# Will this change to a Trainium2 kernel pass its check?

The kernel runs 3 model parts in a row (internvit, dcn, santa) on the 8 cores of one Trainium2 chip. It is written with Tile and Bass and kept as a source tree under src/, which a build step joins into one file. The check builds it, runs it in the instruction-level simulator with the race detector on, and compares the outputs with a reference. The source before the change passes.

## The change

~~~diff
--- a/src/internvit/enter.py
+++ b/src/internvit/enter.py
@@ -8,6 +8,7 @@
     pp = k.arena.pp
     with k.flows.section("vit_attention") as f:
         k.stream.issue(f, "c0")
+        k.spid = k.nc.sync.partition_id()
         turn, proj = Turn(k, f, v), Project(k, f, v)
         vbank = [pp[2][:, i, :].rearrange("p (b c) -> p b c", b=4) for i in range(2)]
         turn.block(2)
@@ -26,17 +27,17 @@
         proj.inverses([pp[2][:, i, :] for i in range(2)], pp[0][:, 0, :])
         proj.close(1, 0, kbank)
         proj.close(0, 0, qbank)
+        f.pe.wait(proj.spreadable)
+        proj.values(0, vbank[0], xa, 0)
+        proj.values(0, vbank[0], xa, 1)
         f.pe.wait(proj.done[1, 0, 1])
         proj.heads(1, 1, kbank, xb)
         proj.close(1, 1, kbank)
         turned = k.late.turn(f, turn.out[7], pp[3][:, 1, :].bitcast(BF16))
-        f.pe.wait(proj.spreadable)
-        proj.values(0, vbank[0], xa, 0)
+        proj.values(1, vbank[1], xb, 0)
         att.max_unit(f, 0, 0, [proj.done[1, 0, 0], proj.done[0, 0, 0], proj.done[1, 1, 0], proj.columns])
-        proj.values(0, vbank[0], xa, 1)
+        proj.values(1, vbank[1], xb, 1)
         att.max_unit(f, 0, 1, [turned])
-        proj.values(1, vbank[1], xb, 0)
-        proj.values(1, vbank[1], xb, 1)
         att.max_unit(f, 0, 2)
         att.max_unit(f, 0, 3)
         f.pe.wait(proj.done[0, 0, 1])
--- a/src/internvit/ln1.py
+++ b/src/internvit/ln1.py
@@ -11,52 +11,60 @@
     def quarter(i):
         v.loaded.append(f.load(f.sp, k.sems.x[i], v.xs[i][:], x[256 * i : 256 * i + 256, :].rearrange("(p t) c -> p t c", t=2)))
         f.finish(v.loaded[i], v.xs[i])
+    k.nc.scalar.preload_act_table_set(LOG_EXP)
     k.apid = k.nc.scalar.partition_id()
     xl = f.load(f.act, k.sems.own[0], v.xl[:], x[bass.ds(k.apid * P, P), :])
     for i, n in enumerate(("g_a", "b_a")):
         f.load(f.act, k.sems.early, v.gb[:, i, :], ins[cfg.N + n].rearrange("(p j) -> p j", p=P))
     for b, n in enumerate("qkv"):
         e = f.load(f.act, k.sems.early, v.brow[0:1, b, :], ins[cfg.N + "b_" + n].rearrange("(o c) -> o c", o=1))
-    k.nc.scalar.preload_act_table_set(LOG_EXP)
+    issued = f.act.tick(k.nc.scalar.copy(v.mr[:, 2:3], k.c.turn[:]))
+    f.finish(issued, k.c.turn)
     quarter(0)
     weights = [f.load(f.sp, k.sems.w[b], v.wraw[:, b], ins[cfg.N + "w_" + n].rearrange("(p j) c -> p j c", p=P)) for b, n in enumerate("qkv")]
     for mark in weights:
         f.finish(mark, v.wraw)
+    f.sp.wait(issued)
     for i in range(1, 4):
         quarter(i)
     f.finish(k.late.load(f, f.sp, k.sems.late), v.pk1)
-    k.spid = k.nc.sync.partition_id()
-    pairs = x[0:384, :].rearrange("(n t) c -> t n c", t=2)
-    for at, n, rows in ((0, 24, pairs[1]), (24, 24, pairs[0]), (48, 16, x[384:512, :]), (64, 64, x[512:1024, :])):
-        own = f.load(f.sp, k.sems.own[1], v.xo[at : at + n, :], rows[bass.ds(k.spid * n, n), :])
-    f.finish(own, v.xo)
-    return xl, e, weights
+    return xl, e, weights, issued
+def own_rows(k, v):
+    pairs = k.ins[cfg.N + "x"][0:384, :].rearrange("(n t) c -> t n c", t=2)
+    x = k.ins[cfg.N + "x"]
+    with k.flows.section("vit_own") as f:
+        pid = k.nc.gpsimd.partition_id()
+        for at, n, rows in ((0, 24, pairs[1]), (24, 24, pairs[0]), (48, 16, x[384:512, :]), (64, 64, x[512:1024, :])):
+            own = f.load(f.pool, k.sems.own[1], v.xo[at : at + n, :], rows[bass.ds(pid * n, n), :])
+        f.finish(own, v.xo)
 def padding(k, v):
     with k.flows.section("vit_padding") as f:
         f.finish(f.dve.tick(k.nc.vector.memset(v.srall[:], 0.0)), v.srall)
-        f.finish(f.dve.tick(k.nc.vector.memset(v.lift[:], 0.0)), v.lift)
-def statistics(k, v, prepare):
+def statistics(k, v, rows_of_bias, scale_weights):
     nc, c, pp = k.nc, k.c, k.arena.pp
     with k.flows.section("vit_statistics") as f:
-        xl, e, weights = start_loads(k, f, v)
+        xl, e, weights, issued = start_loads(k, f, v)
         zeroed = f.dve.tick(nc.vector.memset(v.bsel[:], 0.0))
+        f.finish(f.dve.tick(nc.vector.memset(v.lift[:], 0.0)), v.lift)
         fixed_parts(k, f, v)
         warm(k, pp[1][:, 0, :], 16)
         turn = Turn(k, f, v)
         f.pe.wait(v.loaded[0])
         turn.block(0)
+        turn.block(1)
+        warm(k, pp[1][:, 0, :], 24)
         f.dve.wait(statistics_of(k, f, v.st6, v.xl, 2, xl))
         m = aggregate(k, f, [v.mr[:, 0:2]], [v.st6[:]])
         f.act.wait(m)
         m = f.act.tick(nc.scalar.activation(v.lnv[:], v.mr[:, 1:2], ACT.Ln, bias=c.eps6[:]))
-        f.act.wait(m)
+        f.act.wait(m, issued)
         nc.scalar.activation(v.mr[:, 1:2], v.lnv[:], ACT.Exp, scale=0.5)
         m = f.act.tick(nc.scalar.activation(v.mr[:, 2:3], v.lnv[:], ACT.Exp, scale=-0.5))
-        turn.block(1)
         f.dve.wait(zeroed, e)
         nc.vector.tensor_copy(v.gain[:], v.gb[:, 0, :])
         bsel = f.dve.tick(nc.vector.tensor_copy(v.bsel[:, :, 3:6], v.gb[:, 1, :].unsqueeze(2).broadcast_to([P, cfg.KB, 3])))
         f.finish(bsel, v.bsel, v.gain, v.gb, v.brow)
+        rows_of_bias(f, bsel, *weights)
         f.dve.wait(m)
         m = f.dve.tick(nc.vector.tensor_copy(v.t9[:, :, 0], v.mr[:]))
         nc.vector.tensor_copy(v.t9[:, :, 2], v.mr[:])
@@ -69,7 +77,7 @@
         m = f.dve.tick(nc.vector.tensor_copy(v.sr[0:ROWS, :], out))
         f.finish(m, v.sr, v.mr, v.t9, v.lnv, v.xl, v.st6, c.eps6, pp[2])
         f.finish(t, c.ident, c.ones, pp[1])
-        prepare(f, bsel, *weights)
+        scale_weights(f, bsel, *weights)
         for b, pair in ((0, pp[0]), (1, pp[3])):
             f.finish(turn.out[b], v.xnT, pair)
 def fixed_parts(k, f, v):
--- a/src/internvit/qkv.py
+++ b/src/internvit/qkv.py
@@ -4,18 +4,22 @@
 from src.common.types import ACT, ALU, P
 def lift_rows(k):
     return k.arena.pp[2][0:ROWS, 1, 0:384]
-def prepare(k, f, v, bsel, *weights):
+def rows_of_bias(k, f, v, bsel, *weights):
     nc, c, out = k.nc, k.c, lift_rows(k)
     f.pe.wait(bsel, *weights)
     for j in range(cfg.KB):
         nc.tensor.matmul(out, v.bsel[:, j, :], v.wraw[:, :, j, :], start=j == 0, stop=False)
     m = f.pe.tick(nc.tensor.matmul(out, c.pos[0:1, :], v.brow[0:1, :, :], start=False, stop=False))
     f.finish(m, v.wraw, v.bsel, v.brow, c.pos, k.arena.pp[2])
+def scale_weights(k, f, v, bsel, *weights):
+    nc = k.nc
     f.act.wait(bsel, *weights)
     f.dve.wait(bsel, *weights)
-    for j in range(4):
-        a = nc.scalar.activation(v.ws[:, :, j, :], v.wraw[:, :, j, :], ACT.Identity, scale=v.gain[:, j : j + 1])
-        d = nc.vector.tensor_scalar(v.ws[:, :, 4 + j, :], v.wraw[:, :, 4 + j, :], v.gain[:, 4 + j : 5 + j], None, ALU.mult)
+    for j in range(cfg.KB):
+        if j < 2:
+            a = nc.scalar.activation(v.ws[:, :, j, :], v.wraw[:, :, j, :], ACT.Identity, scale=v.gain[:, j : j + 1])
+        else:
+            d = nc.vector.tensor_scalar(v.ws[:, :, j, :], v.wraw[:, :, j, :], v.gain[:, j : j + 1], None, ALU.mult)
     for m in (f.act.tick(a), f.dve.tick(d)):
         f.finish(m, v.ws, v.wraw, v.gain)
 class Project:
--- a/src/schedule.py
+++ b/src/schedule.py
@@ -1,4 +1,5 @@
 import concourse.bass as bass
+from src.common import consts
 from src.common.types import P
 from src.dcn import cross0, cross1, finish, weights
 from src.internvit import enter, half_b, ln1, qkv
@@ -15,13 +16,15 @@
     pp, tiles = k.arena.pp, arrivals(v, m, d, s)
     att = Attend(k, v, (pp[0], pp[3]), [pp[2][:, i, :] for i in range(2)], [pp[1][:, i, :] for i in range(2)])
     ln1.padding(k, v)
+    consts.make(k)
     with k.x.line(SEMS, [t[:] for t in tiles]) as line:
         internvit(k, line, v, m, d, s, att)
         dcn(k, line, m, d, s)
         tokens(k, line, m, d, s)
 def internvit(k, line, v, m, d, s, att):
-    ln1.statistics(k, v, lambda f, *ready: qkv.prepare(k, f, v, *ready))
+    ln1.statistics(k, v, lambda f, *ready: qkv.rows_of_bias(k, f, v, *ready), lambda f, *ready: qkv.scale_weights(k, f, v, *ready))
     line.gather((v.srall[0 : ln1.ROWS], v.sr[0 : ln1.ROWS], "R p c -> S p R c"))
+    ln1.own_rows(k, v)
     enter.run(k, v, att)
     enter.to_owners(line, v.mixa, v.gotA)
     line.settle()
--- a/src/setup.py
+++ b/src/setup.py
@@ -1,5 +1,4 @@
 from types import SimpleNamespace
-from src.common import consts
 from src.common.params import Pack
 from src.dcn import config as dcn
 from src.dcn import plan as dplan
@@ -13,7 +12,6 @@
     sem, ins = k.tc.alloc_semaphore, k.ins
     some = lambda name, n: [sem(f"{name}{i}") for i in range(n)]
     k.sems = SimpleNamespace(x=some("x", 4), own=some("own", 2), w=some("w", 3), early=sem("early"), late=sem("late"), tail=sem("tail"), rows=sem("rows"))
-    consts.make(k)
     k.stream.plan(vit.loads(ins) + dcn.loads(ins) + santa.loads(ins), SLOTS)
     place, over = k.arena.place, k.arena.over_slots
     v, m, d, s = place("vit", vplan.ENTER), place("mlp", vplan.MLP), place("dcn", dplan.PLACES), place("santa", splan.PLACES)
~~~

## Review

The diff rewrites start_loads and statistics in src/internvit/ln1.py, moves own rows to a gpsimd section and splits prepare into rows_of_bias and scale_weights. This look reads the file around those hunks: which waits, finishes and PSUM tiles stand there before the change, and what do turn.block(0) and turn.block(1) touch?

~~~text
$ cat -n src/internvit/ln1.py | sed -n '1,80p'
1	import concourse.bass as bass
2	from src.internvit import config as cfg
3	from src.common.norm import aggregate
4	from src.common.norm import statistics as statistics_of
5	from src.common.pe import warm
6	from src.common.types import ACT, LOG_EXP, P
7	ROWS = 9
8	DVE_COPIES = (3, 5)
9	def start_loads(k, f, v):
10	    ins, x, v.loaded = k.ins, k.ins[cfg.N + "x"], []
11	    def quarter(i):
12	        v.loaded.append(f.load(f.sp, k.sems.x[i], v.xs[i][:], x[256 * i : 256 * i + 256, :].rearrange("(p t) c -> p t c", t=2)))
13	        f.finish(v.loaded[i], v.xs[i])
14	    k.apid = k.nc.scalar.partition_id()
15	    xl = f.load(f.act, k.sems.own[0], v.xl[:], x[bass.ds(k.apid * P, P), :])
16	    for i, n in enumerate(("g_a", "b_a")):
17	        f.load(f.act, k.sems.early, v.gb[:, i, :], ins[cfg.N + n].rearrange("(p j) -> p j", p=P))
18	    for b, n in enumerate("qkv"):
19	        e = f.load(f.act, k.sems.early, v.brow[0:1, b, :], ins[cfg.N + "b_" + n].rearrange("(o c) -> o c", o=1))
20	    k.nc.scalar.preload_act_table_set(LOG_EXP)
21	    quarter(0)
22	    weights = [f.load(f.sp, k.sems.w[b], v.wraw[:, b], ins[cfg.N + "w_" + n].rearrange("(p j) c -> p j c", p=P)) for b, n in enumerate("qkv")]
23	    for mark in weights:
24	        f.finish(mark, v.wraw)
25	    for i in range(1, 4):
26	        quarter(i)
27	    f.finish(k.late.load(f, f.sp, k.sems.late), v.pk1)
28	    k.spid = k.nc.sync.partition_id()
29	    pairs = x[0:384, :].rearrange("(n t) c -> t n c", t=2)
30	    for at, n, rows in ((0, 24, pairs[1]), (24, 24, pairs[0]), (48, 16, x[384:512, :]), (64, 64, x[512:1024, :])):
31	        own = f.load(f.sp, k.sems.own[1], v.xo[at : at + n, :], rows[bass.ds(k.spid * n, n), :])
32	    f.finish(own, v.xo)
33	    return xl, e, weights
34	def padding(k, v):
35	    with k.flows.section("vit_padding") as f:
36	        f.finish(f.dve.tick(k.nc.vector.memset(v.srall[:], 0.0)), v.srall)
37	        f.finish(f.dve.tick(k.nc.vector.memset(v.lift[:], 0.0)), v.lift)
38	def statistics(k, v, prepare):
39	    nc, c, pp = k.nc, k.c, k.arena.pp
40	    with k.flows.section("vit_statistics") as f:
41	        xl, e, weights = start_loads(k, f, v)
42	        zeroed = f.dve.tick(nc.vector.memset(v.bsel[:], 0.0))
43	        fixed_parts(k, f, v)
44	        warm(k, pp[1][:, 0, :], 16)
45	        turn = Turn(k, f, v)
46	        f.pe.wait(v.loaded[0])
47	        turn.block(0)
48	        f.dve.wait(statistics_of(k, f, v.st6, v.xl, 2, xl))
49	        m = aggregate(k, f, [v.mr[:, 0:2]], [v.st6[:]])
50	        f.act.wait(m)
51	        m = f.act.tick(nc.scalar.activation(v.lnv[:], v.mr[:, 1:2], ACT.Ln, bias=c.eps6[:]))
52	        f.act.wait(m)
53	        nc.scalar.activation(v.mr[:, 1:2], v.lnv[:], ACT.Exp, scale=0.5)
54	        m = f.act.tick(nc.scalar.activation(v.mr[:, 2:3], v.lnv[:], ACT.Exp, scale=-0.5))
55	        turn.block(1)
56	        f.dve.wait(zeroed, e)
57	        nc.vector.tensor_copy(v.gain[:], v.gb[:, 0, :])
58	        bsel = f.dve.tick(nc.vector.tensor_copy(v.bsel[:, :, 3:6], v.gb[:, 1, :].unsqueeze(2).broadcast_to([P, cfg.KB, 3])))
59	        f.finish(bsel, v.bsel, v.gain, v.gb, v.brow)
60	        f.dve.wait(m)
61	        m = f.dve.tick(nc.vector.tensor_copy(v.t9[:, :, 0], v.mr[:]))
62	        nc.vector.tensor_copy(v.t9[:, :, 2], v.mr[:])
63	        f.dve.wait(m)
64	        m = f.dve.tick(nc.vector.tensor_sub(v.t9[:, :, 1], v.mr[:], v.t9[:, :, 0]))
65	        f.pe.wait(m)
66	        out = pp[2][0:ROWS, 0, 0:P]
67	        t = f.pe.tick(nc.tensor.matmul(out, v.t9[:].rearrange("p a b -> p (a b)"), c.ident[:], start=True, stop=True))
68	        f.dve.wait(t)
69	        m = f.dve.tick(nc.vector.tensor_copy(v.sr[0:ROWS, :], out))
70	        f.finish(m, v.sr, v.mr, v.t9, v.lnv, v.xl, v.st6, c.eps6, pp[2])
71	        f.finish(t, c.ident, c.ones, pp[1])
72	        prepare(f, bsel, *weights)
73	        for b, pair in ((0, pp[0]), (1, pp[3])):
74	            f.finish(turn.out[b], v.xnT, pair)
75	def fixed_parts(k, f, v):
76	    on_pool = ((v.va[:, 0, :, 64:128], 1.0, ()), (v.va[:, 1, :, 0:64], 1.0, (v.va,)), (v.mneg[:], 0.0, (v.mneg,)))
77	    on_dve = ((v.ka[64:128, :, :], 0.0, ()), (v.ka[64:65, :, :], 1.0, (v.ka,)), (v.qa[64:128, :, :], 0.0, (v.qa,)))
78	    for lane, parts in ((f.pool, on_pool), (f.dve, on_dve)):
79	        for part, value, tensors in parts:
80	            m = lane.tick(lane.eng.memset(part, value))
~~~

Lines 41-74 showed the waits: the two turn.block calls have PE waits v.loaded[0] only, and pp[2] is finished twice (line 70 and in prepare). The class Turn was not in those lines. This look reads on: what do block and the rest of fixed_parts wait on and write, and which banks?

~~~text
$ cat -n src/internvit/ln1.py | sed -n '80,150p'
80	            m = lane.tick(lane.eng.memset(part, value))
81	            lane.wait(m)
82	            f.finish(m, *tensors)
83	class Turn:
84	    def __init__(self, k, f, v):
85	        self.k, self.f, self.v = k, f, v
86	        self.banks = [k.arena.pp[i][:].rearrange("p b (k q) -> p (b k) q", k=4) for i in (0, 3)]
87	        self.turned, self.out = {}, {}
88	    def block(self, b):
89	        f, v, nc, k = self.f, self.v, self.k.nc, self.k
90	        i, t = b // 2, b % 2
91	        at = cfg.HALF * (i // 2) + 256 * t + P * (i % 2)
92	        bank = self.banks[b % 2]
93	        x = v.xs[i][:, t, :].rearrange("p (f j) -> p j f", j=cfg.KB)
94	        f.pe.wait(self.out.get(b - 2))
95	        for j in range(cfg.KB):
96	            ins = nc.tensor.matmul(bank[:, j, :], x[:, j, :], k.c.ident[:], start=True, stop=True)
97	        self.turned[b] = f.pe.tick(ins)
98	        lane, copy = (f.dve, nc.vector.tensor_copy) if b in DVE_COPIES else (f.act, nc.scalar.copy)
99	        lane.wait(self.turned[b])
100	        self.out[b] = lane.tick(copy(v.xnT[:, :, at : at + P], bank))
101	        if t:
102	            f.finish(self.turned[b], v.xs[i])
~~~

The ln1.py hunks use f.load, f.finish, tick and section through k.flows, whose home is likely src/common/flow.py. This look reads it: does finish on a tensor named twice keep both marks, how does wait count semaphores, and what does a section wait for at entry?

~~~text
$ cat -n src/common/flow.py | sed -n '1,80p'
1	from contextlib import contextmanager
2	ENGINES = ("pe", "act", "dve", "pool", "sp")
3	SETS = 3
4	class Lane:
5	    def __init__(self, eng, sem, section):
6	        self.eng, self.sem, self.section, self.n, self.seen = eng, sem, section, 0, {}
7	    def tick(self, ins):
8	        ins.then_inc(self.sem, 1)
9	        self.n += 1
10	        return (self.sem, self.n, self.section)
11	    def wait(self, *marks):
12	        for mark in marks:
13	            if mark is not None and mark[2] == self.section and self.seen.get(id(mark[0]), 0) < mark[1]:
14	                self.seen[id(mark[0])] = mark[1]
15	                self.eng.wait_ge(mark[0], mark[1])
16	class Flow:
17	    def __init__(self, done, lanes, section):
18	        self.done, self.lanes, self.section, self.loads = done, lanes, section, {}
19	        for name, lane in lanes.items():
20	            setattr(self, name, lane)
21	    def load(self, lane, sem, out, in_):
22	        lane.eng.dma_start(out=out, in_=in_).then_inc(sem, 16)
23	        self.loads[sem] = self.loads.get(sem, 0) + 16
24	        return (sem, self.loads[sem], self.section)
25	    def finish(self, mark, *tensors):
26	        self.done.setdefault(mark[:2], []).extend(t[:] for t in tensors)
27	    def end(self, *tensors, lanes=ENGINES):
28	        for name in lanes:
29	            if self.lanes[name].n:
30	                self.finish((self.lanes[name].sem, self.lanes[name].n), *tensors)
31	class Flows:
32	    def __init__(self, tc):
33	        nc = tc.nc
34	        self.tc, self.count = tc, 0
35	        self.engines = dict(pe=nc.tensor, act=nc.scalar, dve=nc.vector, pool=nc.gpsimd, sp=nc.sync)
36	        shared = dict(pool=tc.alloc_semaphore("pool"), sp=None)
37	        self.sems = [shared | {e: tc.alloc_semaphore(f"{e}{i}") for e in ENGINES[:3]} for i in range(SETS)]
38	    @contextmanager
39	    def section(self, name):
40	        sems = self.sems[self.count % SETS]
41	        self.count += 1
42	        done = {}
43	        flow = Flow(done, {e: Lane(self.engines[e], sems[e], self.count) for e in ENGINES}, self.count)
44	        with self.tc.tile_critical(name=name, done=done):
45	            yield flow
46	            for lane in flow.lanes.values():
47	                if lane.n:
48	                    done.setdefault((lane.sem, lane.n), [])
49	            for sem, n in flow.loads.items():
50	                done.setdefault((sem, n), [])
~~~

Lines 88-102 showed that block(b) reads v.xs[b//2] and k.c.ident and copies from pp[0] or pp[3]; flow.py lines 25-26 keep every mark, and lines 37-40 rotate three semaphore sets with one shared pool semaphore. The diff moves consts.make and partition_id. Which lines read k.c, spid, apid, own, xo or open sections?

~~~text
$ grep -rnE 'spid|apid|\.section\(|sems\.own|\bxo\b|consts\.|k\.c\b *=|\bc\.turn|k\.c\.|v\.lift|srall|\.c,' src
src/outputs.py:4:    eng, pid = (k.nc.scalar, k.apid) if what[0] == "2" else (k.nc.sync, k.spid)
src/internvit/norm2.py:35:        self.cm, self.sqm = center(self.k, f, self.c, self.x2, self.stats[:, 0:64], cfg.D, self.sq, self.helper, self.summed, self.x2m)
src/internvit/norm2.py:42:        self.rsm = inverse_root(self.k, self.f, self.rs[:], self.stats[:, 64:128], self.k.c.eps6, self.varied, 1.0 / cfg.D)
src/internvit/mlp.py:9:    with k.flows.section("vit_mlp_a") as f:
src/internvit/mlp.py:32:        f.finish(b.rsm, pp[3], k.c.eps6)
src/internvit/mlp.py:34:        f.finish(b.varied, m.xhB, m.sqB, m.rsB, k.c.ones)
src/internvit/mlp.py:42:    with k.flows.section("vit_up_b") as f:
src/internvit/mlp.py:81:    with k.flows.section("vit_total_A") as f:
src/internvit/mlp.py:90:    with k.flows.section("vit_total_B") as f:
src/internvit/half_b.py:8:    t = f.pe.tick(turn(k, [psum[:, j, :] for j in range(cfg.KB)], blocks(v.xo[:], cfg.KB)))
src/internvit/half_b.py:13:    f.finish(t, v.xo)
src/internvit/half_b.py:18:    with k.flows.section("vit_half_b") as f:
src/internvit/half_b.py:36:        f.finish(a.rsm, pp[0], k.c.eps6)
src/internvit/half_b.py:40:        f.finish(a.varied, m.xhA, m.sqA, m.rsA, k.c.ones, v.gotA, k.c.ident, v.qa, v.ka, v.va, v.pT)
src/internvit/plan.py:14:    "srall": ([8, 128], BF16, 63488),
src/internvit/plan.py:19:    "xo": ([1024], BF16, 67584),
src/internvit/enter.py:9:    with k.flows.section("vit_attention") as f:
src/internvit/enter.py:59:        f.finish(last, pp[1], v.qa, v.ka, v.va, v.pT, k.c.ident)
src/internvit/enter.py:61:        f.finish(att.read[0], v.srall, v.lift, k.c.invs, k.c.inv)
src/internvit/enter.py:64:        f.finish(proj.const, v.head, v.tail, k.c.rest, k.c.turn)
src/internvit/enter.py:66:        f.finish(att.rowed, v.mneg, v.ws, v.pk1, k.c.ones, k.c.neg)
src/internvit/attend.py:34:            ins = nc.tensor.matmul(buf[0:72, qb * P : (qb + 1) * P], v.mneg[:, s % 2, qb, :], self.k.c.ident[:], start=True, stop=True)
src/internvit/qkv.py:8:    nc, c, out = k.nc, k.c, lift_rows(k)
src/internvit/qkv.py:24:        rows = v.srall[:].rearrange("p r c -> p (r c)")
src/internvit/qkv.py:29:        f, v, nc, c, out = self.f, self.v, self.k.nc, self.k.c, lift_rows(self.k)
src/internvit/qkv.py:37:        self.const = f.dve.tick(nc.vector.scalar_tensor_tensor(v.lift[0:ROWS, :], v.head[0:ROWS, :], c.turn[0:ROWS, :], v.tail[0:ROWS, :], ALU.mult, ALU.add))
src/internvit/qkv.py:59:        m = f.pe.tick(nc.tensor.matmul(bank, v.lift[:, P * i : P * (i + 1)], self.halves[half], start=False, stop=True))
src/internvit/qkv.py:71:            ins = accumulate(self.k, bank[:, b, :], terms + [(self.rows(half, b), v.lift[:, 2 * P :])])
src/internvit/ln1.py:14:    k.apid = k.nc.scalar.partition_id()
src/internvit/ln1.py:15:    xl = f.load(f.act, k.sems.own[0], v.xl[:], x[bass.ds(k.apid * P, P), :])
src/internvit/ln1.py:28:    k.spid = k.nc.sync.partition_id()
src/internvit/ln1.py:31:        own = f.load(f.sp, k.sems.own[1], v.xo[at : at + n, :], rows[bass.ds(k.spid * n, n), :])
src/internvit/ln1.py:32:    f.finish(own, v.xo)
src/internvit/ln1.py:35:    with k.flows.section("vit_padding") as f:
src/internvit/ln1.py:36:        f.finish(f.dve.tick(k.nc.vector.memset(v.srall[:], 0.0)), v.srall)
src/internvit/ln1.py:37:        f.finish(f.dve.tick(k.nc.vector.memset(v.lift[:], 0.0)), v.lift)
src/internvit/ln1.py:39:    nc, c, pp = k.nc, k.c, k.arena.pp
src/internvit/ln1.py:40:    with k.flows.section("vit_statistics") as f:
src/internvit/ln1.py:96:            ins = nc.tensor.matmul(bank[:, j, :], x[:, j, :], k.c.ident[:], start=True, stop=True)
src/schedule.py:24:    line.gather((v.srall[0 : ln1.ROWS], v.sr[0 : ln1.ROWS], "R p c -> S p R c"))
(79 lines in all)
~~~

Section entry and exit go through tile_critical with the done table, per src/common/flow.py line 44. Where in the library is tile_critical defined, and which lines there deal with done?

~~~text
$ grep -rnE 'def tile_critical|tile_critical|critical.*done|done.*critical' lib/concourse
(library or docs, not printed)
~~~

The grep of lib/concourse pointed to tile_rust.pyi line 849 for tile_critical. The grep of src before it showed that vit_attention reads v.srall, v.lift and k.c constants and that half_b reads v.xo. This look reads on from there: who waits at entry and exit when done is given, and what of reused semaphores?

~~~text
$ cat -n lib/concourse/tile_rust.pyi | sed -n '849,925p'
(library or docs, not printed)
~~~

The diff also moves consts.make behind vit_padding and Attend, so src/schedule.py, whose hunks stand in the diff, leads to src/common/consts.py. This look reads that: does make open a section, and which engine writes c.turn, c.ident and c.pos?

~~~text
$ cat -n src/common/consts.py | sed -n '1,60p'
1	from src.common.arena import CONST_AT, CONST_BYTES
2	from src.common.types import ALU, BF16, F32, P
3	PLACES = {
4	    "identf": ([P], F32, 0),
5	    "ident": ([P], BF16, 512),
6	    "ones": ([P], BF16, 768),
7	    "eps6": ([1], F32, 1024),
8	    "eps5": ([1], F32, 1056),
9	    "neg": ([9], BF16, 1088),
10	    "pos": ([9], BF16, 1120),
11	    "invs": ([P], BF16, 1152),
12	    "inv": ([1], BF16, 1408),
13	    "rest": ([1], F32, 1440),
14	    "turn": ([1], F32, 1472),
15	}
16	def make(k):
17	    c, nc = k.arena.place("const", PLACES, CONST_AT, CONST_BYTES), k.nc
18	    k.c = c
19	    with k.flows.section("consts") as f:
20	        m = f.pool.tick(nc.gpsimd.memset(c.identf[:], 1.0))
21	        f.pool.wait(m)
22	        m = f.pool.tick(nc.gpsimd.affine_select(out=c.identf[:], in_=c.identf[:], compare_op=ALU.is_equal, fill=0.0, base=0, pattern=[[-1, P]], channel_multiplier=1))
23	        f.dve.wait(m)
24	        nc.vector.tensor_copy(c.ident[:], c.identf[:])
25	        nc.vector.memset(c.ones[:], 1.0)
26	        nc.vector.memset(c.eps6[:], 1e-6)
27	        nc.vector.memset(c.eps5[:], 1e-5)
28	        for t, at, value in ((c.neg, 0, -1.0), (c.pos, 3, 1.0)):
29	            m = f.dve.tick(nc.vector.memset(t[:], 0.0))
30	            f.dve.wait(m)
31	            nc.vector.memset(t[:, at : at + 3], value)
32	        nc.vector.tensor_add(c.invs[:], c.identf[:, 6:7].broadcast_to([P, P]), c.identf[:, 7:8].broadcast_to([P, P]))
33	        nc.vector.tensor_add(c.inv[:], c.identf[:, 6:7], c.identf[:, 7:8])
34	        m = f.dve.tick(nc.vector.tensor_add(c.rest[:], c.identf[:, 2:3], c.identf[:, 5:6]))
35	        f.dve.wait(m)
36	        f.dve.tick(nc.vector.tensor_scalar(c.turn[:], c.rest[:], -2.0, 1.0, ALU.mult, ALU.add))
37	        f.end(*(getattr(c, n) for n in PLACES), lanes=("dve",))
~~~

Lines 849-855 of tile_rust.pyi hold only the signature of tile_critical, so the entry and clear rules remain open; consts.py showed one section whose DVE mark covers the constants. This look asks the docs: where are done, semaphore clears, entry waits and reuse of a section's semaphores described?

~~~text
$ grep -rnE 'done=|`done`|[Cc]ritical.*(clear|reuse|zero|entry|semaphore)' docs
(library or docs, not printed)
~~~

The docs grep pointed to programming-models/02-tile.md lines 118-160 on critical sections; with done, counts are relative to the section's entry and sections may share semaphores. This look reads the rules there: what does the kernel itself have to order, when must a body wait, and what must the done marks cover?

~~~text
$ cat -n docs/trainium-docs/programming-models/02-tile.md | sed -n '114,164p'
(library or docs, not printed)
~~~

Lines 151-164 of 02-tile.md showed that, with done, Tile makes a body's instruction wait for earlier work on its tensors and later dependent code wait for a listed tile's value, offsets the counts of a listed semaphore at entry and holds an increment for the previous section of that semaphore; between a body's own instructions it puts no waits (line 118). This look reads src/internvit/enter.py: which waits and bank users stand around the moved proj.values, late.turn and max_unit?

~~~text
$ cat -n src/internvit/enter.py | sed -n '1,72p'
1	from src.internvit.ln1 import Turn
2	from src.internvit.qkv import Project
3	from src.common.pe import warm
4	from src.common.types import BF16
5	def to_owners(line, mix, got):
6	    line.swap((got, mix[:].rearrange("p (s q) -> p s q", s=8), "R p s q -> s p R q"))
7	def run(k, v, att):
8	    pp = k.arena.pp
9	    with k.flows.section("vit_attention") as f:
10	        k.stream.issue(f, "c0")
11	        turn, proj = Turn(k, f, v), Project(k, f, v)
12	        vbank = [pp[2][:, i, :].rearrange("p (b c) -> p b c", b=4) for i in range(2)]
13	        turn.block(2)
14	        turn.block(3)
15	        proj.lift()
16	        xa = [turn.out[i] for i in range(2, 4)]
17	        kbank, qbank = pp[1][:, 0, :], pp[1][:, 1, :]
18	        proj.heads(1, 0, kbank, xa)
19	        turn.block(4)
20	        turn.block(5)
21	        proj.heads(0, 0, qbank, xa)
22	        turn.block(6)
23	        turn.block(7)
24	        xb = [turn.out[i] for i in range(4, 8)]
25	        f.pe.wait(proj.const, turn.out[6])
26	        proj.inverses([pp[2][:, i, :] for i in range(2)], pp[0][:, 0, :])
27	        proj.close(1, 0, kbank)
28	        proj.close(0, 0, qbank)
29	        f.pe.wait(proj.done[1, 0, 1])
30	        proj.heads(1, 1, kbank, xb)
31	        proj.close(1, 1, kbank)
32	        turned = k.late.turn(f, turn.out[7], pp[3][:, 1, :].bitcast(BF16))
33	        f.pe.wait(proj.spreadable)
34	        proj.values(0, vbank[0], xa, 0)
35	        att.max_unit(f, 0, 0, [proj.done[1, 0, 0], proj.done[0, 0, 0], proj.done[1, 1, 0], proj.columns])
36	        proj.values(0, vbank[0], xa, 1)
37	        att.max_unit(f, 0, 1, [turned])
38	        proj.values(1, vbank[1], xb, 0)
39	        proj.values(1, vbank[1], xb, 1)
40	        att.max_unit(f, 0, 2)
41	        att.max_unit(f, 0, 3)
42	        f.pe.wait(proj.done[0, 0, 1])
43	        proj.heads(0, 1, qbank, xb, range(4))
44	        f.pe.wait(proj.done["v", 1], proj.done["v", 0])
45	        warm(k, pp[2][:, 1, :], 4)
46	        att.max_row(f, 0)
47	        proj.heads(0, 1, qbank, xb, range(4, 8))
48	        proj.close(0, 1, qbank)
49	        projected = att.projected(f)
50	        att.mixfree = [proj.done[1, 1, 1], proj.done[0, 1, 1]]
51	        att.stage(f, 0, True)
52	        att.stage(f, 1, True, v.mixa)
53	        att.stage(f, 2, True, v.mixa)
54	        k.stream.issue(f, "su0", att.mixfree[1])
55	        last = att.read[att.blocks - 1]
56	        f.finish(att.mixfree[1], v.mixa, v.rc)
57	        f.finish(att.exps[att.blocks - 1], pp[2])
58	        f.finish(att.row[3], v.qa, pp[0], pp[3])
59	        f.finish(last, pp[1], v.qa, v.ka, v.va, v.pT, k.c.ident)
60	        f.finish(projected, v.xnT)
61	        f.finish(att.read[0], v.srall, v.lift, k.c.invs, k.c.inv)
62	        f.finish(proj.done[0, 1, 1], v.rsb)
63	        f.finish(proj.done["v", 1], v.rscol)
64	        f.finish(proj.const, v.head, v.tail, k.c.rest, k.c.turn)
65	        f.finish(turned, v.cols1, v.cols1b)
66	        f.finish(att.rowed, v.mneg, v.ws, v.pk1, k.c.ones, k.c.neg)
~~~

enter.py showed that values writes the pp[2] banks which inverses (line 26) also names, after PE wait proj.spreadable at line 33, and max_unit waits proj.columns. The class Project decides these. This look reads src/internvit/qkv.py: which engine copies from those banks, what are spreadable, columns and done['v',i], and when does values wait?

~~~text
$ cat -n src/internvit/qkv.py | sed -n '19,90p'
19	    for m in (f.act.tick(a), f.dve.tick(d)):
20	        f.finish(m, v.ws, v.wraw, v.gain)
21	class Project:
22	    def __init__(self, k, f, v):
23	        self.k, self.f, self.v, self.done = k, f, v, {}
24	        rows = v.srall[:].rearrange("p r c -> p (r c)")
25	        self.halves = [rows[:, cfg.HALF * h : cfg.HALF * (h + 1)].rearrange("p (n t) -> p t n", t=2) for h in range(2)]
26	    def rows(self, half, b):
27	        return self.halves[half][:, b // 2, P * (b % 2) : P * (b % 2) + P]
28	    def lift(self):
29	        f, v, nc, c, out = self.f, self.v, self.k.nc, self.k.c, lift_rows(self.k)
30	        for j in range(cfg.KB):
31	            ins = nc.tensor.matmul(out, c.neg[:], v.ws[:, :, j, :], start=False, stop=j == cfg.KB - 1)
32	        m = f.pe.tick(ins)
33	        f.dve.wait(m)
34	        nc.vector.tensor_copy(v.head[0:ROWS, :], out)
35	        m = f.dve.tick(nc.vector.tensor_scalar(v.tail[0:ROWS, :], out, c.rest[0:ROWS, :], None, ALU.mult))
36	        f.dve.wait(m)
37	        self.const = f.dve.tick(nc.vector.scalar_tensor_tensor(v.lift[0:ROWS, :], v.head[0:ROWS, :], c.turn[0:ROWS, :], v.tail[0:ROWS, :], ALU.mult, ALU.add))
38	    def inverses(self, banks, columns):
39	        f, v, nc, c = self.f, self.v, self.k.nc, self.k.c
40	        for half in range(2):
41	            m = f.pe.tick(nc.tensor.matmul(banks[half], c.invs[:], self.halves[half], start=True, stop=True))
42	            f.act.wait(m)
43	            self.spreadable = f.act.tick(nc.scalar.copy(v.rsb[:, half, :], banks[half]))
44	        for b in range(8):
45	            ins = nc.tensor.matmul(columns[:, b : b + 1], self.rows(b // 4, b % 4), c.inv[:], start=True, stop=True)
46	        m = f.pe.tick(ins)
47	        f.dve.wait(m)
48	        self.columns = f.dve.tick(nc.vector.tensor_copy(v.rscol[:], columns[:, 0:8]))
49	    def heads(self, i, half, bank, xt, blocks=range(cfg.KB)):
50	        f, v, nc = self.f, self.v, self.k.nc
51	        s = slice(half * cfg.HALF, (half + 1) * cfg.HALF)
52	        f.pe.wait(*xt)
53	        for j in blocks:
54	            nc.tensor.matmul(bank, v.ws[:, i, j, :], v.xnT[:, j, s], start=j == 0, stop=False)
55	    def close(self, i, half, bank):
56	        f, v, nc = self.f, self.v, self.k.nc
57	        s = slice(half * cfg.HALF, (half + 1) * cfg.HALF)
58	        f.pe.wait(self.const)
59	        m = f.pe.tick(nc.tensor.matmul(bank, v.lift[:, P * i : P * (i + 1)], self.halves[half], start=False, stop=True))
60	        f.dve.wait(m, self.spreadable)
61	        for h in range(cfg.HEADS):
62	            a = slice(64 * h, 64 * h + 64)
63	            ins = nc.vector.scalar_tensor_tensor((v.qa, v.ka)[i][0:64, h, s], bank[a, :], (cfg.SCALE, 1.0)[i], v.rsb[a, half, :], ALU.mult, ALU.mult)
64	            self.done[i, half, h] = f.dve.tick(ins)
65	    def values(self, half, bank, xt, part):
66	        f, v, nc = self.f, self.v, self.k.nc
67	        f.pe.wait(*xt, self.const)
68	        for b in (2 * part, 2 * part + 1):
69	            p = half * 4 + b
70	            terms = [(v.xnT[:, j, p * P : (p + 1) * P], v.ws[:, 2, j, :]) for j in range(cfg.KB)]
71	            ins = accumulate(self.k, bank[:, b, :], terms + [(self.rows(half, b), v.lift[:, 2 * P :])])
72	        m = f.pe.tick(ins)
73	        if part:
74	            f.dve.wait(m, self.columns)
75	            for h in range(cfg.HEADS):
76	                c = slice(64 * h, 64 * h + 64)
77	                ins = nc.vector.tensor_mul(v.va[:, h, 4 * half : 4 * half + 4, c], bank[:, :, c], v.rscol[:, 4 * half : 4 * half + 4].unsqueeze(2).broadcast_to([P, 4, 64]))
78	            self.done["v", half] = f.dve.tick(ins)
~~~

qkv.py lines 25-78 showed that values waits its xt marks and proj.const, that spreadable is the later ACT copy of both pp[2] banks, and that DVE reads the V banks after its own PE mark and proj.columns. Two openings remain from the diff: does any line read k.c or k.spid before its new place, and who else uses the own semaphores or CONST_AT?

~~~text
$ grep -rnE '\bk\.c\b|CONST_|spid|sems\.own' src
src/outputs.py:4:    eng, pid = (k.nc.scalar, k.apid) if what[0] == "2" else (k.nc.sync, k.spid)
src/internvit/norm2.py:42:        self.rsm = inverse_root(self.k, self.f, self.rs[:], self.stats[:, 64:128], self.k.c.eps6, self.varied, 1.0 / cfg.D)
src/internvit/mlp.py:32:        f.finish(b.rsm, pp[3], k.c.eps6)
src/internvit/mlp.py:34:        f.finish(b.varied, m.xhB, m.sqB, m.rsB, k.c.ones)
src/internvit/half_b.py:36:        f.finish(a.rsm, pp[0], k.c.eps6)
src/internvit/half_b.py:40:        f.finish(a.varied, m.xhA, m.sqA, m.rsA, k.c.ones, v.gotA, k.c.ident, v.qa, v.ka, v.va, v.pT)
src/internvit/enter.py:59:        f.finish(last, pp[1], v.qa, v.ka, v.va, v.pT, k.c.ident)
src/internvit/enter.py:61:        f.finish(att.read[0], v.srall, v.lift, k.c.invs, k.c.inv)
src/internvit/enter.py:64:        f.finish(proj.const, v.head, v.tail, k.c.rest, k.c.turn)
src/internvit/enter.py:66:        f.finish(att.rowed, v.mneg, v.ws, v.pk1, k.c.ones, k.c.neg)
src/internvit/attend.py:34:            ins = nc.tensor.matmul(buf[0:72, qb * P : (qb + 1) * P], v.mneg[:, s % 2, qb, :], self.k.c.ident[:], start=True, stop=True)
src/internvit/qkv.py:8:    nc, c, out = k.nc, k.c, lift_rows(k)
src/internvit/qkv.py:29:        f, v, nc, c, out = self.f, self.v, self.k.nc, self.k.c, lift_rows(self.k)
src/internvit/qkv.py:39:        f, v, nc, c = self.f, self.v, self.k.nc, self.k.c
src/internvit/ln1.py:15:    xl = f.load(f.act, k.sems.own[0], v.xl[:], x[bass.ds(k.apid * P, P), :])
src/internvit/ln1.py:28:    k.spid = k.nc.sync.partition_id()
src/internvit/ln1.py:31:        own = f.load(f.sp, k.sems.own[1], v.xo[at : at + n, :], rows[bass.ds(k.spid * n, n), :])
src/internvit/ln1.py:39:    nc, c, pp = k.nc, k.c, k.arena.pp
src/internvit/ln1.py:96:            ins = nc.tensor.matmul(bank[:, j, :], x[:, j, :], k.c.ident[:], start=True, stop=True)
src/schedule.py:65:    own = [(s.bd[:, P * i : P * i + P], b_down[bass.ds(k.spid * P + 1024 * i, P)]) for i in range(2)]
src/dcn/rows.py:7:        ins = nc.tensor.transpose(out[64 * h : 64 * h + 64, c : c + P], y[:, j, :], k.c.ident[:])
src/dcn/rows.py:9:    f.finish(t, y, k.c.ident)
src/dcn/cross0.py:76:        f.finish(shared, k.stream.slot("d23"), k.c.ident)
src/dcn/finish.py:9:    root = inverse_root(k, f, rs, mv[:, :, 1], k.c.eps5[r], m)
src/dcn/finish.py:17:    biases = [(k.c.ident[:, r], t[:]) for t in (d.bn, d.bd3)]
src/dcn/finish.py:30:    f.finish(z, p.h2all, d.bn, d.bd3, k.c.ident, k.stream.slot("d23"))
src/dcn/finish.py:50:        f.finish(m, pp[1], p.xp, p.stall, p.mv, p.rs, d.gn, k.c.eps5)
src/dcn/finish.py:52:        f.finish(t, p.y1, k.c.ident)
src/dcn/finish.py:61:        f.finish(b, pp[2], k.c.eps5)
src/dcn/cross1.py:33:        self.shares = f.pe.tick(accumulate(k, self.z2, ((k.c.ident[:], p.d2got[:, r, :]) for r in range(8))))
src/dcn/cross1.py:45:        f.finish(self.rows, p.x2, k.c.identf)
src/dcn/cross1.py:73:        f.finish(shared, k.stream.slot("d23"), k.c.ident)
src/common/params.py:18:        m = f.pe.tick(k.nc.tensor.transpose(psum[:, :n], self.raw[:n, :], k.c.ident[:n, :n]))
src/common/norm.py:21:    return f.pe.tick(accumulate(k, out, ((k.c.ones[:], x[:, j, :]) for j in range(x.shape[1]))))
src/common/arena.py:5:CONST_BYTES = 1536
src/common/arena.py:8:CONST_AT = RING_AT + SLOTS * SLOT_BYTES
src/common/arena.py:9:WORK_AT = CONST_AT + CONST_BYTES
src/common/consts.py:1:from src.common.arena import CONST_AT, CONST_BYTES
src/common/consts.py:17:    c, nc = k.arena.place("const", PLACES, CONST_AT, CONST_BYTES), k.nc
src/common/consts.py:18:    k.c = c
(49 lines in all)
~~~

The grep was cut at 40 of 49 lines; in those shown, k.c is assigned at consts.py line 18, k.spid is read in outputs.py line 4 and schedule.py line 65, and own[1] appears at ln1.py line 31. attend.py was not read, and xo's neighbours in plan.py were not shown. What does the check report for the changed kernel?

## Verdict

1. The change adds an early ACT copy of c.turn into mr column 2, gates SP on it, moves constants, own rows and V matmuls, and splits bias rows from weight scaling.
2. Early copy: it is ACT tick 1. Turn blocks 0 and 1 tick 2 and 3 (ln1.py 98-100), Ln ticks 4. The wait for Ln's mark needs count 4, so Lane.wait (flow.py 11-15) drops issued, count 1, harmlessly. The copy precedes the Exp that overwrites column 2; aggregate is given columns 0-1.
3. SP wait: the copy needs only the earlier consts section (consts.py 36-37), no later SP load, so no cycle appears.
4. Section rotation: vit_own shifts the three sets (flow.py 40). 02-tile.md 157 says that for a listed semaphore Tile offsets the body's counts and holds an increment for the previous section. own[1] still reaches 4 x 16 and lists xo.
5. V banks: values follows PE's wait for spreadable, the last ACT copy of both pp[2] banks (qkv.py 40-43), and proj.const, after DVE's reads of the lift rows. DVE's V products wait for their PE mark and columns; PE's later waits name earlier marks.
6. Bias rows use pp[2] bank 1, the statistics matmul bank 0.
7. Open: attend.py was unread, as were xo's neighbours and the caller at schedule.py 65. The V reorder weighs most; its read lines hold, so passing is likely.

Forecast: passes.

## The check

~~~text
tile_stack_internvit_dcn_santa.py: 37 modules, 1711 lines
Relative error of output 0 in the simulator: 2.665e-03
Relative error of output 1 in the simulator: 4.486e-03
Relative error of output 2 in the simulator: 5.110e-03
1 passed
~~~

## What the pass rests on

The check passed, with relative errors of 2.665e-03, 4.486e-03 and 5.110e-03, so the forecast held; it did not show which wait carries the change. The half-0 V matmuls now precede PE's wait for proj.done[1, 0, 1], as the enter.py hunk shows. Does the kernel still pass when PE's explicit wait for proj.spreadable is taken away?

PE's wait for proj.spreadable guards both pp[2] banks: ACT copies the inverses from them into v.rsb (qkv.py 40-43), and values overwrites them. Before the change, PE first waited for proj.done[1, 0, 1], a DVE mark set after close waited for spreadable, so order was doubled. Now the first half's values runs before that wait, and its own waits, xa and proj.const, precede the copies. Without it, PE writes bank 0 unordered with ACT's read.

~~~diff
--- a/src/internvit/enter.py
+++ b/src/internvit/enter.py
@@ -27,7 +27,6 @@
         proj.inverses([pp[2][:, i, :] for i in range(2)], pp[0][:, 0, :])
         proj.close(1, 0, kbank)
         proj.close(0, 0, qbank)
-        f.pe.wait(proj.spreadable)
         proj.values(0, vbank[0], xa, 0)
         proj.values(0, vbank[0], xa, 1)
         f.pe.wait(proj.done[1, 0, 1])
~~~

The build should pass and the run likely stops in the race detector with a RaceCondition on pp[2], between the PE matmul of values for half 0 and the ACT copy into v.rsb.

~~~text
tile_stack_internvit_dcn_santa.py: 37 modules, 1710 lines
E   concourse.bass_interp.WorkerRaceCondition: Worker process crashed during simulation: 1 (exit code 1), 2 (exit code 1), 3 (exit code 1), 4 (exit code 1), 5 (exit code 1), 6 (exit code 1), 7 (exit code 1), 8 (exit code 1)
E   Worker 1 raised bass_rust.PsumBankConflict: PSUM bank conflict (core 0): PE WRITE(pp2) and the earlier Activation READ(pp2) both use PSUM bank 4, partitions 0-31, and nothing orders them: the earlier instruction is Activation instruction #19 and engine PE is only synchronized with Activation instructions through #17. Two engines may not access one 2048-byte PSUM bank within the same 32-partition quadrant at the same time, reads included and whether or not their bytes overlap (here partitions 0-127 on Activation and 0-127 on PE): the bank is one single-ported RAM per partition and the hardware does not arbitrate. On trn2 the NEFF runs to completion and NRT reports TRAINIUM_NC_ERROR_TYPE_PSUM_COLLISION (NRT_EXEC_COMPLETED_WITH_ERR, code 1004), a colliding read can return corrupted data and a colliding Activation or DVE write is mostly dropped; measured for every pairing of a PE write, an Activation read or write and a DVE read or write in one block, clean across quadrants and across banks. Order the two with a semaphore wait, or put them on different banks. (neuron-cc's scheduler f
E   Prior Instruction I-606 : ACT TensorCopy wait:S[pe2]>=3 out=[dt.float32@timed_kernel/vit_rsb_120_set:[[1024, 128], [1, 512]]] in=[dt.float32@pp2_set:[[1024, 128], [1, 512]]]  update:S[act1]++1 layer=timed_kernel
E   Current Instruction I-629 :  PE Matmult out=[dt.float32@pp2_set:[[1024, 128], [1, 128]]] in=[dt.bfloat16@timed_kernel/vit_ws_125_set+2048:[[3072, 128], [1, 128]], dt.bfloat16@timed_kernel/vit_xnT_115_set:[[8192, 128], [1, 128]]] start_tensor_calc=True stop_tensor_calc=False tile_size=(128, 128) tile_position=(0, 0)  layer=timed_kernel
E   Prior READ AP: PhysicalAccessPattern(ap=[[1024, 128], [1, 512]], offset=0, dtype=dt.float32, dynamic_ap_info=None, memref='pp2', memsetref='pp2_set', shape_register=None, bass_ap=None)
E   Current WRITE AP: PhysicalAccessPattern(ap=[[1024, 128], [1, 128]], offset=0, dtype=dt.float32, dynamic_ap_info=None, memref='pp2', memsetref='pp2_set', shape_register=None, bass_ap=None)
E   Prior Instruction Traceback:
E     File "test_sim_stack_internvit_dcn_santa.py", line 1161, in test_tile_stack_internvit_dcn_santa
E       _rtest()
E     File "test_sim_stack_internvit_dcn_santa.py", line 867, in test_tile_stack_internvit_dcn_santa
E       _ret = tile_stack_internvit_dcn_santa_kernel(tc, ins, outs)
E     File "src/main.py:23, in tile_stack_internvit_dcn_santa_kernel
E       schedule__run(k)
E     File "src/schedule.py:21, in schedule__run
E       schedule__internvit(k, line, v, m, d, s, att)
E     File "src/schedule.py:28, in schedule__internvit
E       internvit_enter__run(k, v, att)
E     File "src/internvit/enter.py:27, in internvit_enter__run
E       proj.inverses([pp[2][:, i, :] for i in range(2)], pp[0][:, 0, :])
E     File "src/internvit/qkv.py:47, in inverses
E       self.spreadable = f.act.tick(nc.scalar.copy(v.rsb[:, half, :], banks[half]))
E   Current Instruction Traceback:
E     File "test_sim_stack_internvit_dcn_santa.py", line 1161, in test_tile_stack_internvit_dcn_santa
E       _rtest()
E     File "test_sim_stack_internvit_dcn_santa.py", line 867, in test_tile_stack_internvit_dcn_santa
E       _ret = tile_stack_internvit_dcn_santa_kernel(tc, ins, outs)
E     File "src/main.py:23, in tile_stack_internvit_dcn_santa_kernel
E       schedule__run(k)
E     File "src/schedule.py:21, in schedule__run
E       schedule__internvit(k, line, v, m, d, s, att)
E     File "src/schedule.py:28, in schedule__internvit
E       internvit_enter__run(k, v, att)
E     File "src/internvit/enter.py:30, in internvit_enter__run
E       proj.values(0, vbank[0], xa, 0)
E     File "src/internvit/qkv.py:75, in values
E       ins = common_pe__accumulate(self.k, bank[:, b, :], terms + [(self.rows(half, b), v.lift[:, 2 * common_types__P :])])
E     File "src/common/pe.py:5, in common_pe__accumulate
E       ins = k.nc.tensor.matmul(out, lhs, rhs, start=i == 0, stop=i == len(terms) - 1, **flags)
E   (The other workers' errors are in this exception's `raised`, and on stderr.)
1 failed
~~~

## Why

In src/internvit/enter.py the change moves both half-0 values calls ahead of PE's wait for proj.done[1, 0, 1], a DVE mark set after close waits for proj.spreadable. PE's own wait for proj.spreadable moves with them, so both ACT copies from pp[2] into v.rsb (qkv.py lines 40-43) precede these matmuls. The changed kernel passed; without that wait worker 1 raised PsumBankConflict, where RaceCondition was forecast: PE's write to pp2, PSUM bank 4, was unordered with ACT's earlier read. The runs do not isolate the early ACT copy, SP's wait, vit_own, the moved constants or the bias rows.

Here the half-0 V matmuls held when PE had first waited for ACT's last copy of the inverses from pp[2], and failed when no PE wait ahead of them covered those copies.

Read before the verdict: src/internvit/ln1.py:1-80, src/internvit/ln1.py:80-150, src/common/flow.py:1-80, lib/concourse/tile_rust.pyi:849-925, src/common/consts.py:1-60, docs/trainium-docs/programming-models/02-tile.md:114-164, src/internvit/enter.py:1-72, src/internvit/qkv.py:19-90.
